# Will this change to a Trainium2 kernel pass its check?

The kernel runs 3 model parts in a row (pe, gru, lumina) on the 8 cores of one Trainium2 chip. It is written with Tile and Bass and kept as a source tree under src/, which a build step joins into one file. The check builds it, runs it in the instruction-level simulator with the race detector on, and compares the outputs with a reference. The source before the change passes.

## The change

~~~diff
--- a/src/common/banks.py
+++ b/src/common/banks.py
@@ -49,12 +49,12 @@
     ("warm_wo2", (5,), "l_wo", "l_wo", ()),
     ("down_late", (5,), "l_wo", "l_wo", ("warm_wo2",)),
     ("shift2", (6,), "l_wo", "l_wo", ("part",)),
-    ("rows0_late", (6,), "l_wo", "l_wo", ("part", "shift2")),
-    ("gate", (0, 2), "l_ff", "l_ff", ()),
-    ("gated", (1, 6), "l_ff", "l_ff", ()),
-    ("part2", (3, 4, 5, 7), "l_down", "l_down", ()),
-    ("sum2", (0, 6), "l_down", "l_down", ()),
-    ("rows2", (1, 2, 3, 4), "l_down", "l_down", ("part2",)),
+    ("gate", (0, 2, 3, 5), "l_ff", "l_ff", ()),
+    ("gated", (1, 6, 4, 7), "l_ff", "l_ff", ()),
+    ("rows0_late", (7,), "l_ff", "l_ff", ("gated",)),
+    ("part2", (0, 1, 2, 6), "l_down", "l_down", ()),
+    ("sum2", (3, 4), "l_down", "l_down", ()),
+    ("rows2", (5, 7, 0, 1), "l_down", "l_down", ("part2",)),
 )
 def checked(rows):
     stage, table = STAGES.index, {}
--- a/src/common/results.py
+++ b/src/common/results.py
@@ -4,7 +4,7 @@
     def __init__(self, k, name, blocks, width):
         self.name, self.keys, self.by_owner = name, [], False
         self.buf = k.nc.dram_tensor(f"rows_{name}", [blocks, CORES, SLOTS, width], BF)
-        self.got = k.tc.alloc_semaphore(f"got_{name}")
+        self.got, self.out = (k.tc.alloc_semaphore(f"{word}_{name}") for word in ("got", "out"))
     def pieces(self, k, *pieces):
         key, parts = f"{self.name}_{len(self.keys)}", []
         for at, src, *marks in pieces:
@@ -14,6 +14,8 @@
             parts.append(([blocks[:, rank] for rank in range(CORES)], src))
         self.keys.append(key)
         return key, parts
+    def sent(self, k):
+        k.nc.gpsimd.nop().then_inc(self.out, 1)
     def spread(self, k, *pieces):
         for i, (at, src, (line, mark)) in enumerate(pieces):
             key, n = f"{self.name}_{i}", src.shape[0]
@@ -22,6 +24,7 @@
             k.x.send(key, dst[:, at * SLOTS : at * SLOTS + n], src, repeat="R p f -> S R p f")
             self.keys.append(key)
         self.by_owner = True
+        self.sent(k)
     def arrived(self, k, line):
         for key in self.keys:
             k.x.arrived(line, key)
--- a/src/common/sections.py
+++ b/src/common/sections.py
@@ -5,7 +5,8 @@
     done = {(r.got, 1): [r.buf[:, :, :]] for r in rows}
     if uses:
         fin = k.tc.alloc_semaphore(f"fin_{name}")
-        done[fin, len(lines)] = [*k.sb.whole(uses), *(r.buf[:, :, :] for r in sends)]
+        done[fin, len(lines)] = k.sb.whole(uses)
+        done |= {(r.out, 1): [r.buf[:, :, :]] for r in sends}
     with k.tc.tile_critical(name=name, done=done):
         yield
         for line in lines:
--- a/src/lumina/mlp.py
+++ b/src/lumina/mlp.py
@@ -17,36 +17,43 @@
                 inst = nc.tensor.matmul(out, lhsT=w[:, c, j * P : (j + 1) * P], rhs=sb.l_sh2[:, c : c + 1], start=(c == 0), stop=(c == KC - 1))
     k.dve.after(k.pe, k.pe.mark(inst))
     return k.dve.mark(nc.vector.tensor_copy(sb.l_bgu[:, :], ps))
-def hidden(k, shifted):
+def hidden(k, shifted, between):
     nc, sb = k.nc, k.sb
-    silu, hid = {}, {}
+    hid, half = {}, PARTS[0].stop
     root = sb.l_rsall[:, :, :].rearrange("p r t -> p (r t)")
     k.act.after(k.dve, shifted)
     k.dve.after(k.dve, shifted)
-    def products(w, ps, j):
-        for c in range(KC):
-            k.x.arrived(k.pe, "h2a" if c < PARTS[0].stop else "h2b")
-            inst = nc.tensor.matmul(ps, lhsT=w[:, c, j * P : (j + 1) * P], rhs=sb.l_h2all[:, :, c], start=(c == 0), stop=(c == KC - 1))
-        k.dve.after(k.pe, k.pe.mark(inst))
-    for j in range(HC):
-        gate, up = sb.bank(BANKS_GATE[j % 2])[:, 0:TOKENS], sb.bank(BANKS_UP[j % 2])[:, 0:TOKENS]
+    for line in (k.act, k.dve):
+        k.pe.after(line, line.n)
+    def products(w, ps, j, chunks):
+        for c in chunks:
+            inst = nc.tensor.matmul(ps, lhsT=w[:, c, j * P : (j + 1) * P], rhs=sb.l_h2all[:, :, c], start=(c == 0), stop=(c == KC - 1), skip_group_check=True)
+        return inst
+    pairs = [(j, *(sb.bank(banks_of[j])[:, 0:TOKENS] for banks_of in (BANKS_GATE, BANKS_UP))) for j in range(HC)]
+    k.x.arrived(k.pe, "h2a")
+    for j, gate, up in pairs:
+        products(sb.l_w_gate, gate, j, range(half))
+        if j == HC - 1:
+            k.pe.after(*between())
+        products(sb.l_w_up, up, j, range(half))
+    k.x.arrived(k.pe, "h2b")
+    k.x.arrived(k.dve, "root")
+    for j, gate, up in pairs:
         sg, u = sb.l_sg[:, j % 2], sb.l_u[:, j % 2]
-        k.pe.after(k.dve, hid.get(j - 2))
-        products(sb.l_w_gate, gate, j)
-        k.x.arrived(k.dve, "root")
+        k.dve.after(k.pe, k.pe.mark(products(sb.l_w_gate, gate, j, range(half, KC))))
         k.dve.after(k.dve, hid.get(j - 2))
         k.act.after(k.dve, k.dve.mark(nc.vector.tensor_mul(sg, gate, root)))
-        silu[j] = k.act.mark(nc.scalar.activation(out=sg, in_=sg, func=ACT.Silu, bias=sb.l_bgu[:, j : j + 1], scale=1.0))
-        products(sb.l_w_up, up, j)
+        silu = k.act.mark(nc.scalar.activation(out=sg, in_=sg, func=ACT.Silu, bias=sb.l_bgu[:, j : j + 1], scale=1.0))
+        k.dve.after(k.pe, k.pe.mark(products(sb.l_w_up, up, j, range(half, KC))))
         k.dve.chain(nc.vector.tensor_mul(u, up, root))
-        k.dve.after(k.act, silu[j])
+        k.dve.after(k.act, silu)
         bias = sb.l_bgu[:, HC + j : HC + j + 1]
         hid[j] = k.dve.mark(nc.vector.scalar_tensor_tensor(out=sb.l_hid[:, j], in0=u, scalar=bias, in1=sg, op0=ALU.add, op1=ALU.mult))
     return hid
-def run(k, x2_mark, shifted, follow):
+def run(k, x2_mark, shifted, between, follow):
     nc, sb = k.nc, k.sb
+    hid = hidden(k, shifted, between)
     k.send_free = k.x.so_far()
-    hid = hidden(k, shifted)
     k.stream.wait(k.pe, "l_down")
     spreads = []
     def product(m, j):
--- a/src/lumina/plan.py
+++ b/src/lumina/plan.py
@@ -71,8 +71,8 @@
 def trunk_use(rows):
     return [row[0] for row in rows if row[0] not in AFTER_TRUNK]
 HEADS_USE = ("k_mats", "k_minus", "v_cols", "pe_x2", "pe_y0", "g_hT", "g_w_o", "g_b_o", "g_yT", "l_qa", "l_ka", "l_va", "l_m2", "l_PT", "l_lnr", "l_rl", "l_mix", "l_w_o", "l_send", "l_recv")
-MIDDLE_USE = ("k_mats", "k_eps", "v_cols", "w_dn_last", "pe_hid", "pe_x2", "pe_y0", "pe_y0n", "g_yT", "g_y1", "l_mod", "l_g2", "l_recv", "l_x2", "l_xT", "l_x2b", "l_c", "l_sq2", "l_rstd", "l_h2", "l_h2all", "l_rsall", "l_w_gate", "l_w_up", "l_sh2", "l_bgu")
-TAIL_USE = (
-    "k_mats", "l_mod", "l_recv", "l_x2", "l_h2all", "l_rsall", "l_u", "l_bgu", "l_w_gate", "l_w_up", "l_w_down", "l_sg", "l_hid", "l_send", "l_y", "l_yn",
+END_USE = (
+    "k_mats", "k_eps", "v_cols", "w_dn_last", "pe_hid", "pe_x2", "pe_y0", "pe_y0n", "g_yT", "g_y1", "l_mod", "l_g2", "l_recv", "l_x2", "l_xT", "l_x2b", "l_c",
+    "l_sq2", "l_rstd", "l_h2", "l_h2all", "l_rsall", "l_w_gate", "l_w_up", "l_w_down", "l_sh2", "l_bgu", "l_u", "l_sg", "l_hid", "l_send", "l_y", "l_yn",
 )
 
--- a/src/pe/attention.py
+++ b/src/pe/attention.py
@@ -8,7 +8,7 @@
 JOBS = [(j, h) for j in range(len(CHUNKS)) for h in range(2)]
 LAST = len(CHUNKS) - 1
 EACH = 65
-WAIT, SPARE = 2, 11
+WAIT, SPARE = 2, 15
 EARLY = 2
 DIVIDE, TURN = 1, 2
 class State:
--- a/src/schedule.py
+++ b/src/schedule.py
@@ -41,6 +41,8 @@
         k.x.arrived(k.pool, "nall")
         wide_rows, narrow_rows = (0, sb.pe_y0n[:, 0, 0:768], (k.act, wide)), (8, sb.pe_y0n[0:32, 1, 0:768], (k.act, narrow))
         k.x.to_first([y0.pieces(k, wide_rows, narrow_rows), y1.pieces(k, (4, sb.g_y1[0:32, 1], (k.act, last)))])
+        for out in (y0, y1):
+            out.sent(k)
         turns, v = project.run(k, folded, angles.mark, ones, seventh.some)
     early = gru.Early(k, g)
     with passage(k, "heads", plan.HEADS_USE):
@@ -52,26 +54,30 @@
         shifted.append(mlp_of_lumina.shift_columns(k, free))
         k.x.arrived(k.pool, "att1")
         k.x.to_first([y1.pieces(k, (0, sb.g_y1[0:64, 0], mark))])
-    with passage(k, "middle", plan.MIDDLE_USE, (y0, y1), (y0_last,)):
+    def last_rows():
+        wide, narrow = mlp.late_rows(k, y, banks.of("rows0_late"))
+        tables.use(k, tables.SILU)
+        k.x.arrived(k.pool, "h2b")
+        y0_last.spread(k, (0, sb.pe_y0n[:, 0, 768:1024], (k.act, wide)), (8, sb.pe_y0n[0:32, 1, 768:1024], (k.act, narrow)))
+        return k.act, narrow
+    def send_rows(part, rows, *ready):
+        k.x.to_first([y2[part].pieces(k, (0, rows, *ready))])
+        y2[part].sent(k)
+    with passage(k, "end", plan.END_USE, (y0, y1), (y0_last, *y2)):
         sixth = mlp.LateChunk(k, 6, banks.of("down_late"))
         x2 = lumina.middle(k, x, send_early, sixth.some)
         mlp.output_chunk(k, y, 6, sixth.ps, sixth.mark)
-        wide, narrow = mlp.late_rows(k, y, banks.of("rows0_late"))
-        warm(k, banks.of("warm_wo2"), 5)
-        k.x.arrived(k.pool, "h2b")
-        y0_last.spread(k, (0, sb.pe_y0n[:, 0, 768:1024], (k.act, wide)), (8, sb.pe_y0n[0:32, 1, 768:1024], (k.act, narrow)))
         for out in (y0, y1):
             out.arrived(k, k.sp)
         k.x.arrived(k.sp, "h2b")
-        tables.use(k, tables.SILU)
+        mlp_of_lumina.run(k, x2, shifted[0], last_rows, send_rows)
+        k.x.departed(k.pool, k.x.so_far())
     y0.store(k, k.outs[0], slice(0, 768), (k.nc.sync,) * 2)
     y1.store(k, k.outs[1])
     with passage(k, "wide", (), (y0_last,)):
         y0_last.arrived(k, k.sp)
     y0_last.store(k, k.outs[0], slice(768, 1024))
-    with passage(k, "tail", plan.TAIL_USE, y2[:1], y2[1:]):
-        mlp_of_lumina.run(k, x2, shifted[0], lambda part, rows, *ready: k.x.to_first([y2[part].pieces(k, (0, rows, *ready))]))
-        k.x.departed(k.pool, k.x.so_far())
+    with passage(k, "first", (), y2[:1]):
         y2[0].arrived(k, k.sp)
     y2[0].store(k, k.outs[2], slice(0, 768))
     with passage(k, "last", (), y2[1:]):
~~~

## Review

The change merges the passages middle and tail into one named end, moves the PSUM banks of the last stages, and adds out semaphores. This look asks how schedule.py orders the passages before the change.

~~~text
$ cat -n src/schedule.py | sed -n '1,80p'
1	from concourse import mybir
2	from src.common import banks, tables
3	from src.common.results import Rows
4	from src.common.sections import passage
5	from src.common.warm import warm
6	from src.gru import layer as gru
7	from src.gru.output import rows as rows_of
8	from src.lumina import enter, fold, plan, project
9	from src.lumina import layer as lumina
10	from src.lumina import mlp as mlp_of_lumina
11	from src.pe import layer as pe
12	from src.pe import mlp
13	def run(k):
14	    with k.tc.manual_schedule(engines={mybir.EngineType.SP}):
15	        stages(k)
16	def stages(k):
17	    sb = k.sb
18	    y0, y0_last, y1 = Rows(k, "y0", 10, 768), Rows(k, "y0_last", 10, 256), Rows(k, "y1", 6, 768)
19	    y2 = [Rows(k, "y2a", 2, 768), Rows(k, "y2b", 2, 768)]
20	    with passage(k, "trunk", plan.trunk_use(sb.rows), (), (y0, y1)):
21	        y, entry, angles = pe.run(k)
22	        angles.spread(k)
23	        ones, folded, y0_rows = enter.blank(k), fold.Fold(k), mlp.RowsOf(k, y, banks.of("rows0"))
24	        weights = lumina.Late(k)
25	        g, late = gru.run(k, entry, weights.beside, folded, angles.make)
26	        x, free = enter.norm_and_send(k, g, late, lambda: y0_rows.turn(range(3)))
27	        weights.behind()
28	        folded.scale()
29	        folded.weights()
30	        last = rows_of(k, sb.l_xT[:, 0:6], (k.dve, x), banks.of("rows1_late"), sb.g_y1[:, 1], k.act)
31	        y0_rows.turn(range(3, 6))
32	        wide, narrow = y0_rows.copy(slice(0, 768))
33	        for line, mark in free:
34	            k.pe.after(line, mark)
35	        project.seed(k, folded, (0,))
36	        seventh = mlp.LateChunk(k, 7, banks.of("down_last"), [(k.act, last)])
37	        seventh.some(20)
38	        k.pe.after(k.act, narrow)
39	        project.seed(k, folded, (1,))
40	        enter.blank_rows(k)
41	        k.x.arrived(k.pool, "nall")
42	        wide_rows, narrow_rows = (0, sb.pe_y0n[:, 0, 0:768], (k.act, wide)), (8, sb.pe_y0n[0:32, 1, 0:768], (k.act, narrow))
43	        k.x.to_first([y0.pieces(k, wide_rows, narrow_rows), y1.pieces(k, (4, sb.g_y1[0:32, 1], (k.act, last)))])
44	        turns, v = project.run(k, folded, angles.mark, ones, seventh.some)
45	    early = gru.Early(k, g)
46	    with passage(k, "heads", plan.HEADS_USE):
47	        lumina.weigh_heads(k, turns, v, early, lambda: mlp.output_chunk(k, y, 7, seventh.ps, seventh.mark))
48	    shifted = []
49	    def send_early():
50	        free = (k.act, k.act.n), (k.dve, k.dve.n)
51	        mark = early.rows()
52	        shifted.append(mlp_of_lumina.shift_columns(k, free))
53	        k.x.arrived(k.pool, "att1")
54	        k.x.to_first([y1.pieces(k, (0, sb.g_y1[0:64, 0], mark))])
55	    with passage(k, "middle", plan.MIDDLE_USE, (y0, y1), (y0_last,)):
56	        sixth = mlp.LateChunk(k, 6, banks.of("down_late"))
57	        x2 = lumina.middle(k, x, send_early, sixth.some)
58	        mlp.output_chunk(k, y, 6, sixth.ps, sixth.mark)
59	        wide, narrow = mlp.late_rows(k, y, banks.of("rows0_late"))
60	        warm(k, banks.of("warm_wo2"), 5)
61	        k.x.arrived(k.pool, "h2b")
62	        y0_last.spread(k, (0, sb.pe_y0n[:, 0, 768:1024], (k.act, wide)), (8, sb.pe_y0n[0:32, 1, 768:1024], (k.act, narrow)))
63	        for out in (y0, y1):
64	            out.arrived(k, k.sp)
65	        k.x.arrived(k.sp, "h2b")
66	        tables.use(k, tables.SILU)
67	    y0.store(k, k.outs[0], slice(0, 768), (k.nc.sync,) * 2)
68	    y1.store(k, k.outs[1])
69	    with passage(k, "wide", (), (y0_last,)):
70	        y0_last.arrived(k, k.sp)
71	    y0_last.store(k, k.outs[0], slice(768, 1024))
72	    with passage(k, "tail", plan.TAIL_USE, y2[:1], y2[1:]):
73	        mlp_of_lumina.run(k, x2, shifted[0], lambda part, rows, *ready: k.x.to_first([y2[part].pieces(k, (0, rows, *ready))]))
74	        k.x.departed(k.pool, k.x.so_far())
75	        y2[0].arrived(k, k.sp)
76	    y2[0].store(k, k.outs[2], slice(0, 768))
77	    with passage(k, "last", (), y2[1:]):
78	        y2[1].arrived(k, k.sp)
79	    y2[1].store(k, k.outs[2], slice(768, 1536), (k.nc.sync, k.nc.scalar))
~~~

The old schedule closed middle before tail and issued the stores of y0 and y1 between them. This look asks which banks and stages each entry in banks.py names and how checked() verifies it.

~~~text
$ cat -n src/common/banks.py | sed -n '1,80p'
1	from src.common.stages import STAGES
2	ROWS = (
3	    ("tile", (0, 1), "start", "qkv", ()),
4	    ("q", (2,), "start", "qkv", ()),
5	    ("k", (3,), "start", "qkv", ()),
6	    ("pair", (4, 5), "start", "qkv", ()),
7	    ("v", (6,), "start", "qkv", ()),
8	    ("spare", (7,), "start", "qkv", ()),
9	    ("max", (0, 1, 2), "att", "att", ()),
10	    ("max_first", (1, 2, 3, 4), "att", "att", ("max",)),
11	    ("score", (3, 4, 5), "att", "att", ("max_first",)),
12	    ("out", (6, 7), "att", "att", ()),
13	    ("own", (1, 2), "att", "att", ("max", "max_first")),
14	    ("wo0", (0,), "att", "att", ("max",)),
15	    ("norm0", (1, 2), "att", "att", ("max", "max_first", "own")),
16	    ("wo1", (0,), "wo", "wo", ()),
17	    ("norm1", (1, 2), "wo", "wo", ()),
18	    ("up0", (3, 4, 0, 1), "wo", "up", ("wo1", "norm1")),
19	    ("wo2", (5,), "wo", "wo", ()),
20	    ("norm2", (6, 7), "wo", "wo", ()),
21	    ("up", (2, 5, 6, 7), "up", "up", ()),
22	    ("down", (0, 1, 2, 3), "down", "down", ()),
23	    ("rows0", (4, 7), "gru_out", "gru_out", ()),
24	    ("gate_rx", (0, 1), "gru", "gru", ()),
25	    ("gate_z", (2, 3), "gru", "gru", ()),
26	    ("gate_h", (4,), "gru", "gru", ()),
27	    ("state", (5, 6), "down", "gru", ()),
28	    ("warm_gru", (7,), "gru", "gru", ()),
29	    ("shift", (7, 3), "gru", "gru", ("gate_z", "warm_gru")),
30	    ("angles", (1,), "gru", "gru", ("gate_rx",)),
31	    ("late", (1, 3), "gru", "gru_out", ("gate_rx", "gate_z", "shift", "angles")),
32	    ("norm_x", (0, 2), "gru_out", "l_in", ()),
33	    ("rows1_late", (5,), "gru_out", "l_in", ()),
34	    ("down_last", (5,), "l_in", "l_qkv", ("rows1_late",)),
35	    ("warm_in", (3,), "l_in", "l_in", ()),
36	    ("pack", (0, 1, 2), "l_qkv", "l_qkv", ()),
37	    ("mean", (3, 4), "l_qkv", "l_qkv", ()),
38	    ("l_v", (6, 7), "l_qkv", "l_qkv", ()),
39	    ("l_score", (0, 1, 2), "l_att", "l_att", ()),
40	    ("l_max", (3, 4, 6), "l_att", "l_att", ()),
41	    ("l_out", (3, 4, 5), "l_att", "l_att", ("l_max",)),
42	    ("l_row", (7, 2), "l_att", "l_att", ("l_score",)),
43	    ("warm_att", (7,), "l_att", "l_att", ("l_row",)),
44	    ("early", (7,), "l_att", "l_att", ("l_row", "warm_att")),
45	    ("part", (0, 1, 2, 6), "l_wo", "l_wo", ()),
46	    ("sum", (7, 0), "l_wo", "l_wo", ("part",)),
47	    ("rows1_early", (2,), "l_wo", "l_wo", ("part",)),
48	    ("l_norm", (3, 4), "l_wo", "l_wo", ()),
49	    ("warm_wo2", (5,), "l_wo", "l_wo", ()),
50	    ("down_late", (5,), "l_wo", "l_wo", ("warm_wo2",)),
51	    ("shift2", (6,), "l_wo", "l_wo", ("part",)),
52	    ("rows0_late", (6,), "l_wo", "l_wo", ("part", "shift2")),
53	    ("gate", (0, 2), "l_ff", "l_ff", ()),
54	    ("gated", (1, 6), "l_ff", "l_ff", ()),
55	    ("part2", (3, 4, 5, 7), "l_down", "l_down", ()),
56	    ("sum2", (0, 6), "l_down", "l_down", ()),
57	    ("rows2", (1, 2, 3, 4), "l_down", "l_down", ("part2",)),
58	)
59	def checked(rows):
60	    stage, table = STAGES.index, {}
61	    for i, (name, banks, first, last, _) in enumerate(rows):
62	        for other, others, a, b, _ in rows[:i]:
63	            meet = stage(first) <= stage(b) and stage(a) <= stage(last) and set(banks) & set(others)
64	            assert not meet or other in rows[i][4], (other, name)
65	        table[name] = banks
66	    return table
67	TABLE = checked(ROWS)
68	def of(name):
69	    banks = TABLE[name]
70	    return banks[0] if len(banks) == 1 else banks
~~~

The schedule shows y0 and y1 passed as sends of trunk, and y0_last as a send of middle. This look asks how passage turns rows, sends and the lines into done entries.

~~~text
$ cat -n src/common/sections.py | sed -n '1,60p'
1	from contextlib import contextmanager
2	@contextmanager
3	def passage(k, name, uses, rows=(), sends=()):
4	    lines = (k.pe, k.act, k.dve, k.pool) if uses else ()
5	    done = {(r.got, 1): [r.buf[:, :, :]] for r in rows}
6	    if uses:
7	        fin = k.tc.alloc_semaphore(f"fin_{name}")
8	        done[fin, len(lines)] = [*k.sb.whole(uses), *(r.buf[:, :, :] for r in sends)]
9	    with k.tc.tile_critical(name=name, done=done):
10	        yield
11	        for line in lines:
12	            line.after(line, line.n)
13	            line.e.nop().then_inc(fin, 1)
~~~

The schedule shows Rows.pieces, spread, arrived and store in use. This look asks how results.py writes, receives and stores the DRAM rows buffer.

~~~text
$ cat -n src/common/results.py | sed -n '1,60p'
1	from src.common.names import BF, CORES
2	SLOTS = 16
3	class Rows:
4	    def __init__(self, k, name, blocks, width):
5	        self.name, self.keys, self.by_owner = name, [], False
6	        self.buf = k.nc.dram_tensor(f"rows_{name}", [blocks, CORES, SLOTS, width], BF)
7	        self.got = k.tc.alloc_semaphore(f"got_{name}")
8	    def pieces(self, k, *pieces):
9	        key, parts = f"{self.name}_{len(self.keys)}", []
10	        for at, src, *marks in pieces:
11	            for pair in marks:
12	                k.pool.after(*pair)
13	            blocks = self.buf[at : at + src.shape[0] // SLOTS]
14	            parts.append(([blocks[:, rank] for rank in range(CORES)], src))
15	        self.keys.append(key)
16	        return key, parts
17	    def spread(self, k, *pieces):
18	        for i, (at, src, (line, mark)) in enumerate(pieces):
19	            key, n = f"{self.name}_{i}", src.shape[0]
20	            k.pool.after(line, mark)
21	            dst = self.buf[:, :, :, :].rearrange("i c b d -> (i c b) d").rearrange("(c r) d -> c r d", c=CORES)
22	            k.x.send(key, dst[:, at * SLOTS : at * SLOTS + n], src, repeat="R p f -> S R p f")
23	            self.keys.append(key)
24	        self.by_owner = True
25	    def arrived(self, k, line):
26	        for key in self.keys:
27	            k.x.arrived(line, key)
28	        line.e.clobber_nop([line.e.lower_ap(self.buf[:, :, :, :])])
29	        line.e.nop().then_inc(self.got, 1)
30	    def store(self, k, out, cols=slice(None), queues=()):
31	        rows, queues = self.buf[:, :, :, :].rearrange("i c b d -> (i c b) d"), queues or (k.nc.sync,)
32	        if self.by_owner:
33	            dst, src = out[:, cols].rearrange("(i c b) d -> c b i d", c=CORES, b=SLOTS), rows.rearrange("(c i b) d -> c b i d", c=CORES, b=SLOTS)
34	            parts = [(dst[c], src[c]) for c in range(CORES)]
35	        else:
36	            dst, src = (ap.rearrange("(r b) d -> b r d", b=SLOTS) for ap in (out[:, cols], rows))
37	            each = src.shape[1] // len(queues)
38	            parts = [(dst[:, at : at + each], src[:, at : at + each]) for at in range(0, src.shape[1], each)]
39	        for i, (out_part, part) in enumerate(parts):
40	            queues[i % len(queues)].dma_start(out=out_part, in_=part, cond=k.pid < 1)
~~~

The schedule shows mlp_of_lumina.run called in tail with x2 and shifted[0]. This look asks how lumina/mlp.py uses its banks and orders them before the change.

~~~text
$ cat -n src/lumina/mlp.py | sed -n '1,80p'
1	from src.common import banks
2	from src.common.names import ACT, ALU, P
3	from src.lumina import mod, reduce
4	from src.lumina.config import GATE_M, HC, KC, PARTS, TOKENS
5	BANKS_GATE, BANKS_UP, BANKS_DOWN, BANKS_SUM, BANKS_ROWS, BANK_SHIFT = (banks.of(n) for n in ("gate", "gated", "part2", "sum2", "rows2", "shift2"))
6	AHEAD = 3
7	def shift_columns(k, free):
8	    nc, sb, ps = k.nc, k.sb, k.sb.bank(BANK_SHIFT)[:, 0 : 2 * HC]
9	    for pair in (*free, (k.dve, k.gains)):
10	        k.pe.after(*pair)
11	    for i, (key, w) in enumerate((("l_gate", sb.l_w_gate), ("l_up", sb.l_w_up))):
12	        for i_half in range(2):
13	            k.stream.wait(k.pe, f"{key}{i_half}")
14	        for j in range(HC):
15	            for c in range(KC):
16	                out = ps[:, HC * i + j : HC * i + j + 1]
17	                inst = nc.tensor.matmul(out, lhsT=w[:, c, j * P : (j + 1) * P], rhs=sb.l_sh2[:, c : c + 1], start=(c == 0), stop=(c == KC - 1))
18	    k.dve.after(k.pe, k.pe.mark(inst))
19	    return k.dve.mark(nc.vector.tensor_copy(sb.l_bgu[:, :], ps))
20	def hidden(k, shifted):
21	    nc, sb = k.nc, k.sb
22	    silu, hid = {}, {}
23	    root = sb.l_rsall[:, :, :].rearrange("p r t -> p (r t)")
24	    k.act.after(k.dve, shifted)
25	    k.dve.after(k.dve, shifted)
26	    def products(w, ps, j):
27	        for c in range(KC):
28	            k.x.arrived(k.pe, "h2a" if c < PARTS[0].stop else "h2b")
29	            inst = nc.tensor.matmul(ps, lhsT=w[:, c, j * P : (j + 1) * P], rhs=sb.l_h2all[:, :, c], start=(c == 0), stop=(c == KC - 1))
30	        k.dve.after(k.pe, k.pe.mark(inst))
31	    for j in range(HC):
32	        gate, up = sb.bank(BANKS_GATE[j % 2])[:, 0:TOKENS], sb.bank(BANKS_UP[j % 2])[:, 0:TOKENS]
33	        sg, u = sb.l_sg[:, j % 2], sb.l_u[:, j % 2]
34	        k.pe.after(k.dve, hid.get(j - 2))
35	        products(sb.l_w_gate, gate, j)
36	        k.x.arrived(k.dve, "root")
37	        k.dve.after(k.dve, hid.get(j - 2))
38	        k.act.after(k.dve, k.dve.mark(nc.vector.tensor_mul(sg, gate, root)))
39	        silu[j] = k.act.mark(nc.scalar.activation(out=sg, in_=sg, func=ACT.Silu, bias=sb.l_bgu[:, j : j + 1], scale=1.0))
40	        products(sb.l_w_up, up, j)
41	        k.dve.chain(nc.vector.tensor_mul(u, up, root))
42	        k.dve.after(k.act, silu[j])
43	        bias = sb.l_bgu[:, HC + j : HC + j + 1]
44	        hid[j] = k.dve.mark(nc.vector.scalar_tensor_tensor(out=sb.l_hid[:, j], in0=u, scalar=bias, in1=sg, op0=ALU.add, op1=ALU.mult))
45	    return hid
46	def run(k, x2_mark, shifted, follow):
47	    nc, sb = k.nc, k.sb
48	    k.send_free = k.x.so_far()
49	    hid = hidden(k, shifted)
50	    k.stream.wait(k.pe, "l_down")
51	    spreads = []
52	    def product(m, j):
53	        k.pe.after(k.dve, hid[j])
54	        w, out = sb.l_w_down[:, j, m * P : (m + 1) * P], sb.bank(BANKS_DOWN[m % 4])[:, 0:TOKENS]
55	        return nc.tensor.matmul(out, lhsT=w, rhs=sb.l_hid[:, j], start=(j == 0), stop=(j == HC - 1))
56	    for m in range(AHEAD):
57	        for j in range(HC - 1):
58	            product(m, j)
59	    for m in range(KC):
60	        ps = sb.bank(BANKS_DOWN[m % 4])[:, 0:TOKENS]
61	        if m >= 4:
62	            k.pe.after(*spreads[m - 4])
63	        for j in range(HC - 1 if m < AHEAD else 0, HC):
64	            inst = product(m, j)
65	        spreads.append(reduce.spread(k, m, ps, k.pe.mark(inst)))
66	        reduce.send(k, "ff", spreads, "h2b")
67	    k.dve.after(k.dve, x2_mark)
68	    for spread in spreads[8:10]:
69	        k.pe.after(*spread)
70	    for half, chunks in enumerate(PARTS):
71	        follow(half, sb.l_yn[:, P * chunks.start : P * chunks.stop], *output(k, half, chunks))
72	def output(k, half, chunks):
73	    nc, sb, marks = k.nc, k.sb, []
74	    sums, mark = reduce.total(k, "ff", half, BANKS_SUM[half])
75	    k.dve.after(k.pe, mark)
76	    each = reduce.count(half) // 2
77	    for side, (line, copy) in enumerate(((k.act, nc.scalar.copy), (k.dve, nc.vector.tensor_copy))):
78	        ps, first = sb.bank_bf(BANKS_ROWS[2 * half + side])[0:32, 0 : each * P], chunks.start + each * side
79	        for i, m in enumerate(range(first, first + each)):
80	            gate, y = mod.vector(k, GATE_M, m), sb.l_y[:, m]
~~~

The diff replaces MIDDLE_USE and TAIL_USE in lumina/plan.py. This look asks which tiles are placed where, and in which stages.

~~~text
$ cat -n src/lumina/plan.py | sed -n '1,77p'
1	from src.common.names import BF, F32, P
2	from src.pe.plan import A0, W_DN
3	W0 = 68608
4	V0 = 4096
5	L0, L1 = A0, A0 + 29184 + 18048
6	ROWS = (
7	    ("l_w_qkv", W0, (P, 12, 576), BF, "down", "l_qkv"),
8	    ("l_w_o", W0 + 13824, (P, 2, 1536), BF, "down", "l_wo"),
9	    ("l_w_mod", W_DN, (P, 12, 1152), BF, "start", "qkv"),
10	    ("l_w_gate", W0 + 47616, (P, 12, 512), BF, "gru", "l_ff"),
11	    ("l_w_up", W0 + 59904, (P, 12, 512), BF, "gru", "l_ff"),
12	    ("l_w_down", W0 + 72192, (P, 4, 1536), BF, "gru", "l_down"),
13	    ("l_silu", 3264, (P, 12), BF, "start", "wo"),
14	    ("l_modown", 3296, (P, 9), F32, "start", "gru"),
15	    ("l_mod", 3360, (P, 8, 9), F32, "start", "end"),
16	    ("l_g1", 3648, (P, 12), F32, "start", "end"),
17	    ("l_g2", 3712, (P, 12), F32, "start", "end"),
18	    ("l_th", 3776, (P, 12), F32, "start", "gru"),
19	    ("l_c0", 3872, (P, 12), F32, "start", "gru"),
20	    ("l_nT", L0 + 25856, (P, 6, 32), BF, "l_in", "l_in"),
21	    ("l_cx", L0 + 26240, (P, 6, 32), F32, "l_in", "l_in"),
22	    ("l_sqx", L0 + 27008, (P, 6, 32), BF, "l_in", "l_in"),
23	    ("l_rx", L0 + 27392, (P, 2, 32), F32, "l_in", "l_in"),
24	    ("l_nall", L0 + 7680, (P, 8, 6, 32), BF, "up", "l_qkv"),
25	    ("l_sh", 3936, (P, 12), BF, "start", "end"),
26	    ("l_brow", W0 + 22272, (P, 576), BF, "gru", "l_qkv"),
27	    ("l_f0", L0 + 5120, (P, 576), F32, "gru", "l_in"),
28	    ("l_f1", L0 + 10752, (P, 576), F32, "gru", "l_in"),
29	    ("l_f2", L0 + 13056, (P, 576), F32, "gru", "l_in"),
30	    ("l_f3", L0 + 15360, (P, 576), F32, "gru", "l_in"),
31	    ("l_f4", L0 + 52480, (P, 576), F32, "gru", "l_in"),
32	    ("l_f5", W0 + 19968, (P, 576), F32, "gru", "l_in"),
33	    ("l_xT", L1, (P, 12, 32), BF, "l_in", "l_wo"),
34	    ("l_angx", W0 + 84480, (P, 8, 2, 32, 2), BF, "gru", "l_in"),
35	    ("l_angn", L0 + 7424, (P, 2, 2, 32), BF, "up", "l_in"),
36	    ("l_cosT", W0 + 86784, (P, 256), BF, "gru", "l_qkv"),
37	    ("l_sinT", W0 + 87296, (P, 256), BF, "gru", "l_qkv"),
38	    ("l_recv", V0, (P, 8, 384), BF, "l_in", "l_down"),
39	    ("l_h2all", V0 + 6144, (P, 8, 12, 32), BF, "l_in", "l_ff"),
40	    ("l_sq", V0 + 18432, (P, 3, 256), BF, "l_qkv", "l_qkv"),
41	    ("l_rs", V0 + 19968, (P, 3, 256), F32, "l_qkv", "l_qkv"),
42	    ("l_ln", V0 + 23040, (P, 3, 256), F32, "l_qkv", "l_qkv"),
43	    ("l_qg", V0 + 26112, (P, 3, 256), BF, "l_qkv", "l_qkv"),
44	    ("l_t1", V0 + 27648, (P, 3, 256), BF, "l_qkv", "l_qkv"),
45	    ("l_t2", V0 + 29184, (P, 3, 256), BF, "l_qkv", "l_qkv"),
46	    ("l_qa", W_DN + 19456, (P, 3, 256), BF, "gru", "l_att"),
47	    ("l_ka", W_DN + 20992, (P, 3, 256), BF, "gru", "l_att"),
48	    ("l_va", W_DN + 22528, (P, 2, 3, 128), BF, "gru", "l_att"),
49	    ("l_PT", V0 + 35328, (P, 3, 2, 256), BF, "l_att", "l_att"),
50	    ("l_lnr", V0 + 38400, (P, 2, 256), F32, "l_att", "l_att"),
51	    ("l_rl", V0 + 40448, (P, 2, 256), F32, "l_att", "l_att"),
52	    ("l_m2", V0 + 42496, (P, 6), BF, "l_att", "l_att"),
53	    ("l_mix", V0 + 42528, (P, 2, 256), BF, "l_in", "l_wo"),
54	    ("l_send", V0 + 43552, (P, 8, 12, 32), BF, "l_wo", "l_down"),
55	    ("l_x2", V0 + 18432, (P, 12, 32), F32, "l_wo", "l_down"),
56	    ("l_x2b", V0 + 19968, (P, 12, 32), BF, "l_wo", "l_wo"),
57	    ("l_c", V0 + 20736, (P, 12, 32), F32, "l_wo", "l_wo"),
58	    ("l_sq2", V0 + 22272, (P, 12, 32), BF, "l_wo", "l_wo"),
59	    ("l_rstd", V0 + 23040, (P, 2, 32), F32, "l_wo", "l_wo"),
60	    ("l_rsall", V0 + 33536, (P, 8, 32), F32, "l_in", "l_ff"),
61	    ("l_u", V0 + 19968, (P, 2, 256), F32, "l_ff", "l_ff"),
62	    ("l_sh2", 1312, (P, 12), BF, "start", "end"),
63	    ("l_bgu", 1280, (P, 8), F32, "start", "end"),
64	    ("l_h2", V0 + 23296, (P, 12, 32), BF, "l_wo", "l_wo"),
65	    ("l_hid", V0 + 24064, (P, 4, 256), BF, "l_ff", "l_down"),
66	    ("l_sg", V0 + 26112, (P, 2, 256), F32, "l_ff", "l_ff"),
67	    ("l_y", V0 + 29696, (P, 12, 32), BF, "l_down", "end"),
68	    ("l_yn", V0 + 30464, (32, 1536), BF, "l_down", "end"),
69	)
70	AFTER_TRUNK = ("l_recv", "l_h2all", "l_rsall", "l_u", "l_bgu", "l_PT", "l_lnr", "l_rl", "l_m2", "l_send", "l_x2", "l_x2b", "l_c", "l_sq2", "l_rstd", "l_h2", "l_hid", "l_sg", "l_y", "l_yn", "g_yT")
71	def trunk_use(rows):
72	    return [row[0] for row in rows if row[0] not in AFTER_TRUNK]
73	HEADS_USE = ("k_mats", "k_minus", "v_cols", "pe_x2", "pe_y0", "g_hT", "g_w_o", "g_b_o", "g_yT", "l_qa", "l_ka", "l_va", "l_m2", "l_PT", "l_lnr", "l_rl", "l_mix", "l_w_o", "l_send", "l_recv")
74	MIDDLE_USE = ("k_mats", "k_eps", "v_cols", "w_dn_last", "pe_hid", "pe_x2", "pe_y0", "pe_y0n", "g_yT", "g_y1", "l_mod", "l_g2", "l_recv", "l_x2", "l_xT", "l_x2b", "l_c", "l_sq2", "l_rstd", "l_h2", "l_h2all", "l_rsall", "l_w_gate", "l_w_up", "l_sh2", "l_bgu")
75	TAIL_USE = (
76	    "k_mats", "l_mod", "l_recv", "l_x2", "l_h2all", "l_rsall", "l_u", "l_bgu", "l_w_gate", "l_w_up", "l_w_down", "l_sg", "l_hid", "l_send", "l_y", "l_yn",
77	)
~~~

The mlp of lumina calls reduce.spread, reduce.send and reduce.total. This look asks how reduce.py uses k.send_free and which buffers it writes.

~~~text
$ cat -n src/lumina/reduce.py | sed -n '1,30p'
1	from src.common.names import P
2	from src.lumina import mod
3	from src.lumina.config import OWN, PARTS
4	def count(part):
5	    return PARTS[part].stop - PARTS[part].start
6	def spread(k, m, ps, mark):
7	    dst, src = k.sb.l_send[:, :, m], ps.rearrange("p (s t) -> p s t", t=OWN)
8	    line, copy = ((k.act, k.nc.scalar.copy), (k.dve, k.nc.vector.tensor_copy))[m % 2]
9	    line.after(k.pe, mark)
10	    k.x.departed(line, k.send_free)
11	    return line, line.mark(copy(dst, src))
12	def send(k, key, spreads, behind):
13	    for i, chunks in enumerate(PARTS):
14	        if len(spreads) == chunks.stop:
15	            for line, mark in spreads[-2:]:
16	                k.pool.after(line, mark)
17	            dst = k.sb.l_recv[:, :, :].rearrange("p r (m t) -> p r m t", t=OWN)[:, :, chunks].rearrange("p r m t -> p r (m t)")
18	            k.x.scatter(f"{key}{i}", dst, k.sb.l_send[:, :, chunks].rearrange("p s m t -> p s (m t)"), (k.pool, behind))
19	def total(k, key, part, bank):
20	    cols, n = slice(PARTS[part].start * OWN, PARTS[part].stop * OWN), count(part) * OWN
21	    ps = k.sb.bank(bank)[:, 0:n]
22	    k.x.arrived(k.pe, f"{key}{part}")
23	    for r in range(8):
24	        inst = k.nc.tensor.matmul(ps, lhsT=k.sb.k_ident[:, :], rhs=k.sb.l_recv[:, r, cols], start=(r == 0), stop=(r == 7))
25	    return ps.rearrange("p (m t) -> p m t", t=OWN), k.pe.mark(inst)
26	def gated(k, key, part, bank, which, out):
27	    sums, mark = total(k, key, part, bank)
28	    gate = mod.vector(k, which, PARTS[part].start, count(part)).unsqueeze(2).broadcast_to([P, count(part), OWN])
29	    k.dve.after(k.pe, mark)
30	    return k.dve.chain(k.nc.vector.tensor_mul(out, sums, gate))
~~~

The schedule calls LateChunk, output_chunk and late_rows of pe/mlp.py. This look asks which engines read and write their banks and with which marks.

~~~text
$ cat -n src/pe/mlp.py | sed -n '45,117p'
45	            k.up_done[j // 4] = k.pe.n
46	    return act
47	def move_residual(k, mark, cols):
48	    k.pool.after(k.dve, mark)
49	    bias = k.sb.v_bdls[:, :].unsqueeze(2).broadcast_to([P, KC, cols.stop - cols.start])
50	    k.x2_moved = k.pool.mark(k.nc.gpsimd.tensor_add(k.sb.pe_x2[:, :, cols], k.sb.pe_x2e[:, :, cols], bias))
51	def output_chunk(k, y, m, ps, mark):
52	    k.dve.after(k.pe, mark)
53	    y[m] = k.dve.mark(
54	        k.nc.vector.scalar_tensor_tensor(
55	            out=k.sb.pe_y0[:, m], in0=ps, scalar=vectors.col(k, "pe_ls_m", m), in1=k.sb.pe_x2[:, m], op0=ALU.mult, op1=ALU.add
56	        )
57	    )
58	def down(k, act, follow):
59	    nc, sb = k.nc, k.sb
60	    y = {}
61	    k.dve.after(k.pool, k.x2_moved)
62	    for m in range(NOW):
63	        ps = sb.bank(BANKS_DOWN[m % 4])[:, 0:OWN]
64	        k.pe.after(k.act, act[HC // 2])
65	        k.pe.after(k.dve, y.get(m - 4))
66	        for j in range(HC):
67	            if m == 0:
68	                k.pe.after(k.act, act[j])
69	                if j % 4 == 0:
70	                    k.stream.wait(k.pe, f"w_dn{j // 4}")
71	            inst = nc.tensor.matmul(ps, lhsT=sb.w_dn[:, j, m * P : (m + 1) * P], rhs=sb.pe_hid[:, j], start=(j == 0), stop=(j == HC - 1))
72	        output_chunk(k, y, m, ps, k.pe.mark(inst))
73	        follow(m, y[m])
74	    k.down_done = k.pe.n
75	    return y
76	class LateChunk:
77	    def __init__(self, k, m, bank, free=()):
78	        self.k, self.free, self.next = k, free, 0
79	        self.ps, self.cols = k.sb.bank(bank)[:, 0:OWN], slice((m - NOW) * P, (m - NOW + 1) * P)
80	    def some(self, count=HC):
81	        k = self.k
82	        if not self.next:
83	            k.stream.wait(k.pe, "w_dn_last")
84	            for pair in self.free:
85	                k.pe.after(*pair)
86	        for j in range(self.next, min(self.next + count, HC)):
87	            inst = k.nc.tensor.matmul(self.ps, lhsT=k.sb.w_dn_last[:, j, self.cols], rhs=k.sb.pe_hid[:, j], start=(j == 0), stop=(j == HC - 1), skip_group_check=True)
88	        self.next += count
89	        if self.next >= HC:
90	            self.mark = k.pe.mark(inst)
91	class RowsOf:
92	    def __init__(self, k, y, banks):
93	        self.k, self.y = k, y
94	        self.a, self.b = k.sb.bank_bf(banks[0]), k.sb.bank_bf(banks[1])[0:32]
95	    def turn(self, chunks):
96	        k, sb = self.k, self.k.sb
97	        for m in chunks:
98	            k.pe.after(k.dve, self.y[m])
99	            k.nc.tensor.transpose(self.a[:, m * P : (m + 1) * P], sb.pe_y0[:, m, 0:P], sb.k_ident[:, :])
100	            inst = k.nc.tensor.transpose(self.b[:, m * P : (m + 1) * P], sb.pe_y0[:, m, P:OWN], sb.k_ident[:, :])
101	        self.turned = k.pe.mark(inst)
102	    def copy(self, cols):
103	        k, sb = self.k, self.k.sb
104	        k.act.after(k.pe, self.turned)
105	        wide = k.act.mark(k.nc.scalar.copy(sb.pe_y0n[:, 0, cols], self.a[:, cols]))
106	        return wide, k.act.mark(k.nc.scalar.copy(sb.pe_y0n[0:32, 1, cols], self.b[:, cols]))
107	def late_rows(k, y, bank):
108	    nc, sb, n = k.nc, k.sb, (KC - NOW) * P
109	    a, b, cols = sb.bank_bf(bank)[:, 0:n], sb.bank_bf(bank)[0:32, n : 2 * n], slice(NOW * P, KC * P)
110	    for m in range(NOW, KC):
111	        k.pe.after(k.dve, y[m])
112	        at = slice((m - NOW) * P, (m - NOW + 1) * P)
113	        nc.tensor.transpose(a[:, at], sb.pe_y0[:, m, 0:P], sb.k_ident[:, :])
114	        inst = nc.tensor.transpose(b[:, at], sb.pe_y0[:, m, P:OWN], sb.k_ident[:, :])
115	    k.act.after(k.pe, k.pe.mark(inst))
116	    wide = k.act.mark(nc.scalar.copy(sb.pe_y0n[:, 0, cols], a))
117	    return wide, k.act.mark(nc.scalar.copy(sb.pe_y0n[0:32, 1, cols], b))
~~~

The schedule calls lumina.middle before late_rows of pe/mlp.py. This look asks what lumina/layer.py does in middle.

~~~text
$ cat -n src/lumina/layer.py | sed -n '1,27p'
1	from src.lumina import attention, enter, load, output
2	def prefetch_early(k):
3	    for key, out, in_ in load.output_weights(k):
4	        k.stream.push(key, out, in_, [(k.pe, k.up_done[7])])
5	class Late:
6	    def __init__(self, k):
7	        self.k, self.free, self.loads = k, [(k.pe, k.down_done)], load.mlp_weights(k)
8	    def beside(self):
9	        for key, pieces in self.loads[:2]:
10	            self.k.stream.pieces(key, pieces, self.free, 4)
11	    def behind(self):
12	        self.k.x.off(self.k.sp, "nall")
13	        for key, pieces in self.loads[2:]:
14	            self.k.stream.pieces(key, pieces, self.free, 4)
15	class Angles:
16	    def __init__(self, k):
17	        self.batch, self.mark = enter.load_angles(k), None
18	    def spread(self, k):
19	        self.turn = enter.spread_angles(k, self.batch)
20	    def make(self):
21	        self.mark = self.turn()
22	def weigh_heads(k, turns, v, early, spare):
23	    mixed = attention.run(k, turns, v, early.seed, early.make, spare)
24	    early.keep()
25	    output.partials(k, mixed)
26	def middle(k, x, idle, fill):
27	    return output.finish(k, x, idle, fill)
~~~

Layer.py of lumina delegates to output.py. This look asks how the h2 rows are built and sent there.

~~~text
$ cat -n src/lumina/output.py | sed -n '1,52p'
1	from src.common import banks, consts, norm
2	from src.common.names import P
3	from src.common.warm import warm
4	from src.lumina import mod, reduce
5	from src.lumina.config import EPS, GATE_A, KC, OWN, PARTS, TOKENS, WIDTH
6	BANKS, BANKS_SUM, BANKS_NORM, BANK_SPARE = (banks.of(n) for n in ("part", "sum", "l_norm", "warm_wo2"))
7	def partials(k, mixed):
8	    nc, sb = k.nc, k.sb
9	    spreads, banks_of = [], lambda m: sb.bank(BANKS[m % 4])[:, 0:TOKENS]
10	    for i in range(2):
11	        k.stream.wait(k.pe, f"l_w_o{i}")
12	    def product(m, chunk):
13	        if m >= 4 and chunk == 0:
14	            k.pe.after(*spreads[m - 4])
15	        for h in ((0, 1), (2,))[chunk]:
16	            k.pe.after(k.dve, mixed[h])
17	        w = sb.l_w_o[:, chunk, m * P : (m + 1) * P]
18	        return nc.tensor.matmul(banks_of(m), lhsT=w, rhs=sb.l_mix[:, chunk], start=chunk == 0, stop=chunk == 1)
19	    for m in range(4):
20	        product(m, 0)
21	    for m in range(KC):
22	        if m >= 4:
23	            product(m, 0)
24	        mark = k.pe.mark(product(m, 1))
25	        spreads.append(reduce.spread(k, m, banks_of(m), mark))
26	        reduce.send(k, "att", spreads, "nall")
27	def finish(k, x_mark, idle, fill):
28	    nc, sb = k.nc, k.sb
29	    idle()
30	    parts = []
31	    k.dve.after(k.dve, x_mark)
32	    for part, chunks in enumerate(PARTS):
33	        x2 = sb.l_x2[:, chunks]
34	        reduce.gated(k, "att", part, BANKS_SUM[part], GATE_A, x2)
35	        rounded = k.dve.mark(nc.vector.tensor_add(sb.l_x2b[:, chunks], x2, sb.l_xT[:, chunks]))
36	        x2_mark = k.dve.mark(nc.vector.tensor_add(x2, x2, sb.l_xT[:, chunks]))
37	        parts += [(sb.l_x2b[:, m], k.dve, rounded) for m in range(chunks.start, chunks.stop)]
38	    total = norm.sums(k, parts, BANKS_NORM[0], OWN)
39	    def gather(part, mark):
40	        chunks = PARTS[part]
41	        k.pool.after(k.dve, mark)
42	        k.x.gather(f"h2{'ab'[part]}", sb.l_h2all[:, :, chunks].rearrange("p r c t -> p r (c t)"), sb.l_h2[:, chunks].rearrange("p c t -> p (c t)"), (k.pool, "att1"))
43	    steps = norm.split_norm(
44	        k, x2_mark, sb.l_x2[:, :, :], total, sb.l_c[:, :, :], sb.l_sq2[:, :, :], sb.l_rstd[:, 1], sb.l_rstd[:, 0], KC, OWN, WIDTH,
45	        consts.eps(k, EPS), BANKS_NORM, sb.l_h2[:, :, :], sb.l_g2[:, :], PARTS, gather,
46	    )
47	    next(steps)
48	    warm(k, BANK_SPARE, 3)
49	    k.pool.after(k.act, norm.finish(steps))
50	    k.x.gather("root", sb.l_rsall[:, :, :], sb.l_rstd[:, 0])
51	    fill()
52	    return x2_mark
~~~

Output.py of lumina showed norm.split_norm writing l_c, l_sq2 and l_rstd. This look asks which engines read l_c and l_x2b and whether marks follow.

~~~text
$ cat -n src/common/norm.py | sed -n '1,65p'
1	from src.common.names import ACT, ALU, P
2	def sums(k, parts, bank, n):
3	    for i, part in enumerate(parts):
4	        mark = sum_part(k, part, bank, n, i == 0, i == len(parts) - 1)
5	    return mark
6	def sum_part(k, part, bank, n, first, last):
7	    rows, line, mark = part
8	    k.pe.after(line, mark)
9	    inst = k.nc.tensor.matmul(k.sb.bank(bank)[:, 0:n], lhsT=k.sb.k_ones[:, :], rhs=rows, start=first, stop=last)
10	    return k.pe.mark(inst) if last else 0
11	def root(k, bank, n, mark, width, eps, ln, rstd):
12	    nc = k.nc
13	    k.act.after(k.pe, mark)
14	    m = k.act.mark(nc.scalar.activation(out=ln, in_=k.sb.bank(bank)[:, 0:n], func=ACT.Ln, scale=1.0 / width, bias=eps))
15	    k.act.after(k.act, m)
16	    m = k.act.mark(nc.scalar.activation(out=rstd, in_=ln, func=ACT.Exp, scale=-0.5))
17	    return m
18	def finish(steps):
19	    while True:
20	        try:
21	            next(steps)
22	        except StopIteration as end:
23	            return end.value
24	class Stepwise:
25	    def __init__(self, k, line, x, xb, c, sq, rs, width, eps, banks):
26	        self.k, self.line, self.x, self.xb, self.c, self.sq, self.rs = k, line, x, xb, c, sq, rs
27	        self.width, self.eps, self.banks, self.chunks, self.n = width, eps, banks, x.shape[1], x.shape[2]
28	    def row(self, ap):
29	        return ap.unsqueeze(1).broadcast_to([P, self.chunks, self.n])
30	    def wide(self, column):
31	        return column.unsqueeze(2).broadcast_to([P, self.chunks, self.n])
32	    def sums(self, x_mark, ready, gain):
33	        k, nc = self.k, self.k.nc
34	        total = sums(k, [(self.xb[:, i], *ready) for i in range(self.chunks)], self.banks[0], self.n)
35	        k.dve.after(k.pe, total)
36	        k.dve.after(k.dve, x_mark)
37	        mean = self.row(k.sb.bank(self.banks[0])[:, 0 : self.n])
38	        self.centred = k.dve.mark(nc.vector.scalar_tensor_tensor(out=self.c, in0=mean, scalar=-1.0 / self.width, in1=self.x, op0=ALU.mult, op1=ALU.add))
39	        self.line.after(k.dve, self.centred)
40	        inst = nc.vector.tensor_mul(self.sq, self.c, self.c) if self.line is k.dve else nc.scalar.activation(out=self.sq, in_=self.c, func=ACT.Square)
41	        self.squared = self.line.mark(inst)
42	        k.pool.after(self.line, self.squared)
43	        self.gained = k.pool.chain(nc.gpsimd.tensor_mul(self.c, self.c, self.wide(gain)))
44	    def root(self):
45	        total = sums(self.k, [(self.sq[:, i], self.line, self.squared) for i in range(self.chunks)], self.banks[1], self.n)
46	        self.rooted = root(self.k, self.banks[1], self.n, total, self.width, self.eps, self.rs[:, 1], self.rs[:, 0])
47	    def finish(self, out, bias):
48	        k, nc = self.k, self.k.nc
49	        k.dve.after(k.pool, self.gained)
50	        k.dve.after(k.act, self.rooted)
51	        k.dve.chain(nc.vector.tensor_mul(self.c, self.c, self.row(self.rs[:, 0])))
52	        return k.dve.mark(nc.vector.tensor_add(out, self.c, self.wide(bias)))
53	def split_norm(k, x_mark, x, total, c, sq, ln, rstd, chunks, n, width, eps, banks, out, gain, parts, follow):
54	    nc = k.nc
55	    k.dve.after(k.pe, total)
56	    k.dve.after(k.dve, x_mark)
57	    mean = k.sb.bank(banks[0])[:, 0:n].unsqueeze(1).broadcast_to([P, chunks, n])
58	    centred = k.dve.chain(nc.vector.scalar_tensor_tensor(out=c, in0=mean, scalar=-1.0 / width, in1=x, op0=ALU.mult, op1=ALU.add))
59	    k.act.after(k.dve, centred)
60	    squared = k.act.mark(nc.scalar.activation(out=sq, in_=c, func=ACT.Square))
61	    for i, part in enumerate(parts):
62	        wide = gain[:, part].unsqueeze(2).broadcast_to([P, part.stop - part.start, n])
63	        follow(i, k.dve.mark(nc.vector.tensor_mul(out[:, part], c[:, part], wide)))
64	    yield
65	    return root(k, banks[1], n, sums(k, [(sq[:, i], k.act, squared) for i in range(chunks)], banks[1], n), width, eps, ln, rstd)
~~~

The plan places l_u over l_x2b and l_c; PE waits for the ACT and DVE marks at the start of the new hidden, and norm.py marks those readers. MIDDLE_USE names pe_hid, pe_x2, pe_y0, pe_y0n and w_dn_last beside tiles of lumina. This look asks where the pe plan places them.

~~~text
$ cat -n src/pe/plan.py | sed -n '1,53p'
1	from src.common.names import BF, F32, P
2	from src.pe.config import FIRST
3	W_QKV, W_O, W_UP, W_DN, A0 = 4096, 10240, 26624, 92160, 157696
4	X_TILES = W_DN + 45056
5	DN_COLS = 6 * P
6	ROWS = (
7	    ("w_qkv", W_QKV, (P, 3, 8, P), BF, "start", "qkv"),
8	    ("w_qkvg", W_DN + 27648, (P, 3, 8, P), BF, "start", "qkv"),
9	    ("w_o", W_O, (P, 8, 1024), BF, "start", "wo"),
10	    ("w_up", W_UP, (P, 8, 8, 512), BF, "start", "up"),
11	    ("w_dn_last", W_DN, (P, 32, 2 * P), BF, "att", "l_wo"),
12	    ("w_dn", W_DN + 16384, (P, 32, DN_COLS), BF, "att", "down"),
13	    ("pe_x", X_TILES, (P, 10, 1024), BF, "start", "qkv"),
14	    ("pe_hT", A0, (P, 8, 1280), BF, "start", "qkv"),
15	    ("pe_hn", W_DN + 33792, (P, 4, 1024), BF, "start", "qkv"),
16	    ("pe_qb", A0 + 20736, (P, 2, 2, 512), BF, "start", "qkv"),
17	    ("pe_t1", A0 + 26624, (P, 2, 512), BF, "start", "qkv"),
18	    ("pe_t2", W_DN + 41984, (P, 2, 512), BF, "start", "qkv"),
19	    ("pe_cvb", A0 + 28672, (P, P), F32, "start", "qkv"),
20	    ("pe_qa", A0 + 29184, (P, 2, 1280), BF, "start", "att"),
21	    ("pe_ka", A0 + 34304, (P, 2, 1280), BF, "start", "att"),
22	    ("pe_va", A0 + 39424, (P, 10, 2, 66), BF, "start", "att"),
23	    ("pe_cosT", A0 + 44544, (P, 1280), BF, "start", "qkv"),
24	    ("pe_sinT", A0 + 47104, (P, 1280), BF, "start", "qkv"),
25	    ("pe_mixall", A0 + 49664, (P, 8, 160), BF, "start", "wo"),
26	    ("v_bqkv", A0 + 53504, (1, 3, P), BF, "start", "qkv"),
27	    ("pe_angn", A0 + 52224, (P, 2, 10, 32), BF, "start", "qkv"),
28	    ("pe_angx", A0 + 42080, (P, 8, 2, 32, 2), BF, "start", "qkv"),
29	    ("pe_PT0", A0, (P, 10, 512), BF, "att", "att"),
30	    ("pe_PT1", A0 + 10240, (P, 10, 512), BF, "att", "att"),
31	    ("pe_m2", A0 + 20480, (P, 2, 4, 2), F32, "att", "att"),
32	    ("pe_m1", A0 + 20608, (P, 2, 4), BF, "att", "att"),
33	    ("pe_mixt", A0 + 20672, (P, 4, P), BF, "att", "att"),
34	    ("pe_rl", A0 + 21696, (P, 2, 4), F32, "att", "att"),
35	    ("pe_mix", A0 + 24768, (P, 8, 160), BF, "att", "wo"),
36	    ("pe_xo", A0 + 44544, (P, 2, 1024), BF, "att", "att"),
37	    ("pe_x2e", W_QKV, (P, 8, 160), F32, "att", "up"),
38	    ("pe_x2", A0, (P, 8, 160), F32, "up", "l_wo"),
39	    ("pe_c0", A0 + 21728, (P, 8, FIRST), F32, "att", "wo"),
40	    ("pe_x2b0", A0 + 27328, (P, 8, FIRST), BF, "att", "att"),
41	    ("pe_sq0", A0 + 42080, (P, 8, FIRST), BF, "att", "wo"),
42	    ("pe_h2a", A0 + 43104, (P, 8, FIRST), BF, "att", "wo"),
43	    ("pe_rs0", A0 + 52224, (P, 2, FIRST), F32, "att", "wo"),
44	    ("pe_x2b", A0 + 5120, (P, 8, 96), BF, "wo", "wo"),
45	    ("pe_c", A0 + 7680, (P, 8, 64), F32, "wo", "wo"),
46	    ("pe_cb", A0 + 11776, (P, 8, 32), F32, "wo", "wo"),
47	    ("pe_sq", A0 + 12800, (P, 8, 96), BF, "wo", "wo"),
48	    ("pe_h2", A0 + 15360, (P, 8, 96), BF, "wo", "up"),
49	    ("pe_rstd", A0 + 17920, (P, 2, 96), F32, "wo", "wo"),
50	    ("pe_hid", A0 + 29184, (P, 32, 160), BF, "wo", "l_wo"),
51	    ("pe_y0", A0 + 19200, (P, 8, 160), BF, "down", "l_wo"),
52	    ("pe_y0n", A0 + 21760, (P, 2, 1024), BF, "down", "l_wo"),
53	)
~~~

Every bank reader traced so far is covered. What does the run give?

## Verdict

1. The change joins middle and tail, moves the l_ff and l_down banks and gives row buffers out semaphores.
2. The fin_middle boundary ordered l_u (V0+19968, 2048 bytes) behind l_x2b and l_c. Now PE waits for ACT and DVE marks before its first product, and DVE waits for PE before writing l_u; norm.py lines 60 and 63 mark the ACT and DVE readers of l_c.
3. The same wait covers banks 0 and 2 to 7 left by middle. Bank 7 holds rows0_late until PE waits for the narrow ACT copy, ahead of up[3]. Products into banks 0, 1, 2 and 6 follow hid[0] to hid[2]; sum2 and rows2 come after hid[3], and spreads[8:10] free banks 0 and 1.
4. pe_y0 and pe_y0n now live into l_ff; the plans show no l_ff or l_down tile at A0.
5. l_send: send_free is taken after hidden, so it counts y0_last.
6. Each out semaphore gets one increment in its section, and END_USE is the union of both lists.
7. The heaviest risk is the overlay in the joined section; step 2 closes it.

Forecast: passes.

## The check

~~~text
tile_stack_pe_gru_lumina.py: 47 modules, 2424 lines
Relative error of output 0 in the simulator: 2.944e-03
Relative error of output 1 in the simulator: 4.072e-03
Relative error of output 2 in the simulator: 4.547e-03
1 passed
~~~

## What the pass rests on

The run passed, with relative errors from 2.944e-03 to 4.547e-03. Bank 7 first holds the transposes of rows0_late and then up[3]; the wait on the mark that last_rows returns stands between them in hidden. Does the check fail once PE no longer waits there for the ACT copies?

In hidden of src/lumina/mlp.py, between() puts the rows0_late transposes into bank 7, and ACT copies them to pe_y0n. The next PE product writes up[3] into the same bank 7. The wait on the narrow ACT mark orders both copies before that write. Without it, the transposes and their ACT copies stay, but PE begins up[3] straight away, with no other wait between. ACT then reads bank 7 unordered with the PE write, which the race detector should report.

~~~diff
--- a/src/lumina/mlp.py
+++ b/src/lumina/mlp.py
@@ -34,7 +34,7 @@
     for j, gate, up in pairs:
         products(sb.l_w_gate, gate, j, range(half))
         if j == HC - 1:
-            k.pe.after(*between())
+            between()
         products(sb.l_w_up, up, j, range(half))
     k.x.arrived(k.pe, "h2b")
     k.x.arrived(k.dve, "root")
~~~

Data race: the race detector should report a PE matmul into bank 7 of psum_banks against the ACT copy of late_rows, in src/pe/mlp.py lines 116 or 117, on at least one worker.

~~~text
tile_stack_pe_gru_lumina.py: 47 modules, 2424 lines
E   concourse.bass_interp.WorkerRaceCondition: Worker process crashed during simulation: 1 (exit code 1), 2 (exit code 1), 3 (exit code 1), 4 (exit code 1), 5 (exit code 1), 6 (exit code 1), 7 (exit code 1), 8 (exit code 1)
E   Worker 1 raised bass_rust.PsumBankConflict: PSUM bank conflict (core 0): Activation READ(psum_banks) and the earlier PE WRITE(psum_banks) both use PSUM bank 7, partitions 0-31, and nothing orders them: the earlier instruction is PE instruction #2873 and engine Activation is only synchronized with PE instructions through #2870. Two engines may not access one 2048-byte PSUM bank within the same 32-partition quadrant at the same time, reads included and whether or not their bytes overlap (here partitions 0-127 on PE and 0-127 on Activation): the bank is one single-ported RAM per partition and the hardware does not arbitrate. On trn2 the NEFF runs to completion and NRT reports TRAINIUM_NC_ERROR_TYPE_PSUM_COLLISION (NRT_EXEC_COMPLETED_WITH_ERR, code 1004), a colliding read can return corrupted data and a colliding Activation or DVE write is mostly dropped; measured for every pairing of a PE write, an Activation read or write and a DVE read or write in one block, clean across quadrants and across banks. Order the two with a semaphore wait, or put them on different banks. (neuron-cc's s
E   Prior Instruction I-6021 :  PE Matmult out=[dt.float32@psum_banks_set+3584:[[4096, 128], [1, 256]]] in=[dt.bfloat16@timed_kernel/l_h2all_207_set+64:[[3072, 128], [384, 8], [1, 32]], dt.bfloat16@timed_kernel/l_w_up_179_set+1408:[[6144, 128], [1, 128]]] start_tensor_calc=False stop_tensor_calc=False tile_size=(128, 128) tile_position=(0, 0)  layer=timed_kernel
E   Current Instruction I-6010 : ACT TensorCopy wait:S[line_pe]>=339 out=[dt.bfloat16@timed_kernel/pe_y0n_155_set+768:[[2048, 128], [1, 256]]] in=[dt.bfloat16@psum_banks_set+7168:[[8192, 128], [1, 256]]]  update:S[line_act]++1 layer=timed_kernel
E   Prior WRITE AP: PhysicalAccessPattern(ap=[[4096, 128], [1, 256]], offset=3584, dtype=dt.float32, dynamic_ap_info=None, memref='psum_banks', memsetref='psum_banks_set', shape_register=None, bass_ap=None)
E   Current READ AP: PhysicalAccessPattern(ap=[[8192, 128], [1, 256]], offset=7168, dtype=dt.bfloat16, dynamic_ap_info=None, memref='psum_banks', memsetref='psum_banks_set', shape_register=None, bass_ap=None)
E   Prior Instruction Traceback:
E     File "test_sim_stack_pe_gru_lumina.py", line 1161, in test_tile_stack_pe_gru_lumina
E       _rtest()
E     File "test_sim_stack_pe_gru_lumina.py", line 867, in test_tile_stack_pe_gru_lumina
E       _ret = tile_stack_pe_gru_lumina_kernel(tc, ins, outs)
E     File "src/main.py:35, in tile_stack_pe_gru_lumina_kernel
E       schedule__run(k)
E     File "src/schedule.py:15, in schedule__run
E       schedule__stages(k)
E     File "src/schedule.py:73, in schedule__stages
E       lumina_mlp__run(k, x2, shifted[0], last_rows, send_rows)
E     File "src/lumina/mlp.py:55, in lumina_mlp__run
E       hid = lumina_mlp__hidden(k, shifted, between)
E     File "src/lumina/mlp.py:38, in lumina_mlp__hidden
E       products(sb.l_w_up, up, j, range(half))
E     File "src/lumina/mlp.py:30, in products
E       inst = nc.tensor.matmul(ps, lhsT=w[:, c, j * common_names__P : (j + 1) * common_names__P], rhs=sb.l_h2all[:, :, c], start=(c == 0), stop=(c == lumina_config__KC - 1), skip_group_check=True)
E   Current Instruction Traceback:
E     File "test_sim_stack_pe_gru_lumina.py", line 1161, in test_tile_stack_pe_gru_lumina
E       _rtest()
E     File "test_sim_stack_pe_gru_lumina.py", line 867, in test_tile_stack_pe_gru_lumina
E       _ret = tile_stack_pe_gru_lumina_kernel(tc, ins, outs)
E     File "src/main.py:35, in tile_stack_pe_gru_lumina_kernel
E       schedule__run(k)
E     File "src/schedule.py:15, in schedule__run
E       schedule__stages(k)
E     File "src/schedule.py:73, in schedule__stages
E       lumina_mlp__run(k, x2, shifted[0], last_rows, send_rows)
E     File "src/lumina/mlp.py:55, in lumina_mlp__run
E       hid = lumina_mlp__hidden(k, shifted, between)
E     File "src/lumina/mlp.py:37, in lumina_mlp__hidden
E       between()
E     File "src/schedule.py:58, in last_rows
E       wide, narrow = pe_mlp__late_rows(k, y, common_banks__of("rows0_late"))
E     File "src/pe/mlp.py:116, in pe_mlp__late_rows
E       wide = k.act.mark(nc.scalar.copy(sb.pe_y0n[:, 0, cols], a))
E   (The other workers' errors are in this exception's `raised`, and on stderr.)
1 failed
~~~

## Why

In hidden of src/lumina/mlp.py, between() puts the rows0_late transposes into PSUM bank 7, and ACT copies them to pe_y0n. PE then waits on line_act for the mark of the second copy before up[3] overwrites the bank. The run without that wait failed on all eight workers; worker 1 raised PsumBankConflict on bank 7 between a PE matmul for l_w_up and the ACT copy at src/pe/mlp.py line 116. The runs do not isolate the wait of PE at the start of hidden, the out semaphores or SPARE = 15.

To carry away: the kernel held where the ACT copies of rows0_late were ordered before the next product in their bank, by the boundary after middle before the change and by the wait on line_act after it, and failed without that wait.

Read before the verdict: src/schedule.py:1-80, src/common/banks.py:1-80, src/common/sections.py:1-60, src/common/results.py:1-60, src/lumina/mlp.py:1-80, src/lumina/plan.py:1-77, src/lumina/reduce.py:1-30, src/pe/mlp.py:45-117, src/lumina/layer.py:1-27, src/lumina/output.py:1-52, src/common/norm.py:1-65, src/pe/plan.py:1-53.
